# Will this change to a Trainium2 kernel pass its check?

The kernel runs 3 model parts in a row (falcon, hunyuan, whisper) on the 8 cores of one Trainium2 chip. It is written with Tile and Bass and kept as a source tree under src/, which a build step joins into one file. The check builds it, runs it in the instruction-level simulator with the race detector on, and compares the outputs with a reference. The source before the change passes.

## The change

~~~diff
--- a/src/common/layout.py
+++ b/src/common/layout.py
@@ -36,7 +36,7 @@
     wmod345=R0, p=R4, cpt=R4 + 4096, mix2=R4 + 7168, mix2T=R4 + 9984, q2=R4 + 12096, x2b=R4 + 13632, csq=R4 + 15744,
     qc=R5, cT=R5 + 3072, x2rows=R5 + 5184, rall=R5 + 8000, x2tok=R5 + 11072, cAll=R3,
     w_up=R1, part=R1 + 16896, w_down=R0, gate=R0 + 16896, hid=R0 + 22528,
-    t4=R4, o=R4 + 5632, xb=R4 + 7168, u3=R4 + 17856, recv=R2, outg=R2 + 16896,
+    t4=R4, o=R4 + 5632, xb=R4 + 7168, u3=R4 + 17856, recv0=R1 + 25344, outg0=R1 + 28160, recv=R2, outg=R2 + 16896,
 )
 EARLY = [(E1, R2 - 1568), (E2, E3)]
 HUNYUAN_KEPT = [(E3, SHARED[0])]
@@ -47,7 +47,7 @@
     xot=(1, 2), mxt=(3,), acc=(0, 1, 2),
     cacc=(0, 1), cs=(3, 4, 7, 3, 0, 1, 4, 7), css=(2,), ctp=(5,), cpv=(6,), m2t=(2,), coacc=(0, 1, 7),
     mean=(3,), var=(4,), gps=(6, 7, 6), bps=(5,), xps=(6, 7),
-    up=(0, 1, 2, 3, 4, 5), dn=(0, 1, 2, 3, 4, 0, 1, 2, 3, 4, 0, 1, 2, 3, 4, 0, 1, 0),
+    up=(0, 1, 2, 3, 4, 5), dn=(6, 7, 6, 0, 1, 2) + (0, 1) * 6,
 )
 WHISPER = dict(
     mem0=R2, mem1=R2 + 2560, mem2=R2 + 5120,
@@ -55,7 +55,7 @@
 )
 WHISPER_EARLY = [(E1, R2), (E2, E3), (R4 + 9280, R4 + 17856)]
 WHISPER_BESIDE = [(R3, E2), (R1 + 7680, R1 + 16896), (R5, R5 + 11072), (R4 + 17856, R0), (R0 + 31744, R5),
-                  (R1 + 25344, R3), (R0 + 16896, R0 + 22528)]
+                  (R0 + 16896, R0 + 22528), (R2 + 16896, R2 + 19712)]
 WHISPER_BEHIND = [(R1 + 16896, R1 + 25344), (R0 + 26368, R0 + 31744), (R0 + 12800, R0 + 16896), (R4, R4 + 9280),
                   (R2 + 12800, R2 + 16896), (R2 + 19712, R1)]
 WHISPER_KEPT = WHISPER_BESIDE + WHISPER_BEHIND
@@ -90,10 +90,11 @@
     ffn = _of(HUNYUAN, w_up=16896, part=8448, w_down=16896, gate=5632, hid=9216, t4=6336, xb=2112, u3=4608,
               recv=33792, cAll=16896, rall=3072, x2tok=2112)
     _apart("whisper's first weights beside hunyuan's ffn", ffn + HUNYUAN_KEPT + WHISPER_EARLY)
-    down = _of(HUNYUAN, part=8448, w_down=16896, hid=9216, t4=5632, o=2112, recv=33792, x2tok=2112)
+    down = _of(HUNYUAN, part=8448, w_down=16896, hid=9216, t4=5632, o=2112, recv0=5632, recv=16896, x2tok=2112)
+    down.append((R2 + 19712, R2 + 33792))
     down += _of(WHISPER, memT=7680)
     _apart("whisper's first stages beside hunyuan's down projection", down + HUNYUAN_KEPT + WHISPER_EARLY + WHISPER_BESIDE)
     late = _of(WHISPER, memT=7680, w_up=12800, w_down=12800, w_coO=2560, w_coC=1280)
-    outg = (HUNYUAN["outg"], HUNYUAN["outg"] + 2816)
+    outg = (HUNYUAN["outg0"], HUNYUAN["outg0"] + 2816)
     _apart("whisper's x beside its own tiles", late + WHISPER_KEPT + WHISPER_EARLY + [outg])
 
--- a/src/hunyuan/ffn.py
+++ b/src/hunyuan/ffn.py
@@ -63,7 +63,7 @@
             copy(nc, ACT, part[:, cols], d)
             if cols.stop == D:
                 how = dict(rearrange="R p (S n) -> S p R n", sizes={"n": SL})
-                k.exchange.broadcast(k.recv[tt][:], part[:], "down", **how)
+                k.exchange.broadcast(k.recv[tt][:], part[:], "down" if tt else "sent", **how)
         return out
     def tile(self, tt):
         with self.k.nc.named_scope(f"down_tile{tt}"):
@@ -79,7 +79,7 @@
             nc.vector.tensor_tensor(t4[:, 1, :], t4[:, 0, :], k.gsl[:], ALU.mult)
             nc.vector.tensor_tensor(o[:], t4[:, 1, :], k.x2tok[:, tt, :], ALU.add)
             if tt == 0:
-                k.outg[tt].share(k.exchange, o[:], "down")
+                k.outg[tt].share(k.exchange, o[:], "sent")
                 k.outg[tt].store(nc.sync, k.out[block(tt), :])
             else:
                 k.outg[tt].to_rank0(k.exchange, o[:], own=True, group="down")
--- a/src/hunyuan/plan.py
+++ b/src/hunyuan/plan.py
@@ -65,7 +65,9 @@
     k.rall = k.at("rall", [128, 8, OWN], F32)
     k.x2tok = k.at("x2tok", [128, NT, SL], BF)
     k.cAll = [k.at("cAll", [128, 8, KT, HALF], BF, plus=8448 * hf) for hf in range(2)]
-    k.exchange.open(Block([k.m345, *k.cAll, k.rall, k.x2tok], 7))
+    k.recv = [k.at("recv0", [128, 8, SL], BF)]
+    k.outg = [Rows(k.at("outg0", [128, 8, SL], BF))]
+    k.exchange.open(Block([k.m345, *k.cAll, k.rall, k.x2tok, k.recv[0], k.outg[0]], 9))
     k.x2T = k.xpT
     alloc_cross(k)
     q2 = [cq_group(k, 0)]
@@ -106,7 +108,7 @@
     turn_mix2(k, 8, KT)
     warm_pe(k, 1, 4)
     co_part(k, accs, 8, KT)
-def ffn_up(k, meanwhile, load_next):
+def ffn_up(k, down, meanwhile, load_next):
     nc = k.nc
     centre(k)
     meanwhile[0]()
@@ -129,10 +131,16 @@
     own_gate(k)
     load_next()
     up_first(k, {4: lambda: residual_rows(k)})
-    for ht in range(HT):
-        up_second(k, ht)
+    up_second(k, 0)
+    up_second(k, 1)
+    down.tile(0)
+    up_second(k, 2)
+    up_second(k, 3)
+    up_second(k, 4)
+    down.finish(0)
+    up_second(k, 5)
 def down_tiles(k):
-    k.recv = [k.at("recv", [128, 8, SL], BF, plus=2816 * i) for i in range(NT)]
-    k.outg = [Rows(k.at("outg", [128, 8, SL], BF, plus=2816 * i)) for i in range(NT)]
-    return [*k.recv, *k.outg]
+    k.recv += [k.at("recv", [128, 8, SL], BF, plus=2816 * i) for i in range(1, NT)]
+    k.outg += [Rows(k.at("outg", [128, 8, SL], BF, plus=2816 * i)) for i in range(1, NT)]
+    return [*k.recv[1:], *k.outg[1:]]
 
--- a/src/schedule.py
+++ b/src/schedule.py
@@ -24,12 +24,12 @@
     hunyuan.to_x1(h)
     hunyuan.to_x2(h, lambda: load_ahead(w))
     pieces = [lambda: turn_ahead(w, 0), lambda: [turn_ahead(w, f) for f in (1, 2)]]
-    hunyuan.ffn_up(h, pieces, load_next=lambda: load_whisper(w))
+    down = Down(h)
+    hunyuan.ffn_up(h, down, pieces, load_next=lambda: load_whisper(w))
     tiles = [*hunyuan.down_tiles(h), *whisper.receive_tiles(w)]
-    program.exchange.open(Block(tiles, 13 + 20))
+    program.exchange.open(Block(tiles, 11 + 20))
     whisper.take_rows(w, h.outg[0])
     whisper.start(w)
-    down = Down(h)
     whisper.to_x1(w, down)
     whisper.to_cross_mix(w, down)
     whisper.to_output(w)
--- a/src/whisper/plan.py
+++ b/src/whisper/plan.py
@@ -48,75 +48,71 @@
     k.bg = background(k)
     k.bg.units.update(down.units)
     run, warm = k.bg.run, lambda n, bank=4: keep_warm(k, n, bank)
-    down.tile(0)
     down.tile(1)
     k.lnA, out = feature_columns(k, k.rowsA, "lnA", "lnA", F32)
     out()
     qkv_bias(k)
-    down.finish(0)
     load_rest(k)
-    down.tile(2)
-    down.finish(1)
     more_constants(k)
-    down.tile(3)
     ln1_normalize(k)
-    run("D40 D41")
+    run("D20 D21")
     ln1_transpose(k)
-    run("D42")
+    run("D22")
     out = residual_columns(k)
     project_qkv(k, 0)
     project_qkv(k, 1)
     out()
-    down.finish(2)
+    down.finish(1)
     evacuate_qk(k)
     swap_c(k)
     project_qkv(k, 2)
     self_transposes(k)
-    run("k_bias K00")
+    run("D30")
     self_scores(k, 0)
     self_scores(k, 1)
     evacuate_v(k)
-    run("K01 D50")
+    run("D31 D32")
     self_softmax(k, 0)
     self_softmax(k, 1)
     self_mix_transpose(k, (0, 1))
     self_mix(k, (0, 1))
     gather_mixO(k)
-    run("D51 K10")
+    run("D40 D41")
+    down.finish(2)
     self_transposes_c(k)
-    run("D52")
+    run("D42")
     self_scores(k, 2)
-    run("K11 M0")
+    run("D50")
     self_softmax(k, 2)
-    run("K20")
+    run("D51")
     self_mix_transpose(k, (2,))
     self_mix(k, (2,))
     gather_mixC(k)
     row_tables(k)
     late_constants(k)
-    run("K21 T30 T31")
+    run("D52 k_bias K00 K01")
     down.finish(3)
     down.store(1, 2, 3)
-    run("own K30")
+    run("own K10")
     k.res1 = residual(k, k.xb, 4, 0, "res1")
-    o_projection(k, lambda: run("K31"), lambda: run("T40"))
+    o_projection(k, lambda: run("K11"), lambda: run("M0"))
 def to_cross_mix(k, down):
     bg, run, warm = k.bg, k.bg.run, lambda n, bank: keep_warm(k, n, bank)
-    run("norms T41")
+    run("norms K20")
     down.finish(4)
-    run("M2 K40")
+    run("T30 K21")
     fold_cq(k)
     down.finish(5)
     down.store(4, 5)
     bg.loads += late_weights(k)
-    run("K41 T50")
+    run("T31 T40")
     spread_cq(k)
-    run("T51")
+    run("K30 K31 M2")
     swap_k(k, 0, 4)
     down.settle()
-    run("v_bias K50")
+    run("T41 T50 T51")
     cross_q(k)
-    run("K51 M4", load=False)
+    run("K40 K41 K50 K51 M4 v_bias", load=False)
     swap_cq(k)
     cross_q_tiles(k)
     bg.settle()
~~~

## Review

The diff moves recv[0] and outg[0] of hunyuan to new offsets recv0 and outg0 and opens them earlier in src/hunyuan/plan.py. This look at src/common/layout.py is to find out which bases R0 to R5 and E1 to E3 have, and which tiles lie near R1 + 25344 and R1 + 28160.

~~~text
$ cat -n src/common/layout.py | sed -n '1,80p'
1	KB = 1024
2	END = 207 * KB + 512
3	SHARED = (209920, END)
4	FALCON = dict(
5	    w_up0=0, w_up1=16 * KB,
6	    x_late=0,
7	    h_in=16 * KB,
8	    w_o=32 * KB,
9	    mix_in=48 * KB,
10	    outbuf=32 * KB,
11	    own=76 * KB,
12	    h2=64 * KB,
13	    x2=80 * KB,
14	    mix_src=88 * KB,
15	    x=92 * KB, xn=100 * KB, h=108 * KB, w_qkv=124 * KB, v=148 * KB, ka=153 * KB, qa=161 * KB, pt=169 * KB,
16	    mix=181 * KB, junk=182 * KB,
17	    w_up2=92 * KB, w_up3=108 * KB, w_down1=124 * KB, w_down2=140 * KB, recv=156 * KB, part=168 * KB,
18	    rest=181 * KB,
19	)
20	FALCON_KEPT = [(189 * KB, SHARED[0])]
21	FALCON_BANKS = dict(acc=(0, 1), s0=(2,), s1=(3,), st=(4,), pv=(6, 7))
22	R4 = 0
23	R0 = R4 + 24640
24	R5 = R0 + 32768
25	E1 = R5 + 13824
26	R2 = E1 + 21440
27	R1 = R2 + 34144
28	R3 = R1 + 30976
29	E2 = R3 + 16896
30	E3 = E2 + 23904
31	HUNYUAN = dict(
32	    wmod01=R2, bm01r=R2 + 11264, wqkv=R2 + 16896, bqkvr=R2 + 28512, cond=R2 + 29568, hrows=R2 + 29920,
33	    bqkv=R2 - 1056, sq=R2 - 1568, ss=R2 - 1184, hT=R2, zn=R2 + 30048, wmod2=R3 + 9856, z=R3 + 5632,
34	    w_o=R1, w_cq=R0, w_co=R2, qT=R4, kT=R4 + 3072, V=R4 + 6144, pt=R4 + 8288, mix=R4 + 22112,
35	    memx=R3, wckv=R5 + 8192,
36	    wmod345=R0, p=R4, cpt=R4 + 4096, mix2=R4 + 7168, mix2T=R4 + 9984, q2=R4 + 12096, x2b=R4 + 13632, csq=R4 + 15744,
37	    qc=R5, cT=R5 + 3072, x2rows=R5 + 5184, rall=R5 + 8000, x2tok=R5 + 11072, cAll=R3,
38	    w_up=R1, part=R1 + 16896, w_down=R0, gate=R0 + 16896, hid=R0 + 22528,
39	    t4=R4, o=R4 + 5632, xb=R4 + 7168, u3=R4 + 17856, recv=R2, outg=R2 + 16896,
40	)
41	EARLY = [(E1, R2 - 1568), (E2, E3)]
42	HUNYUAN_KEPT = [(E3, SHARED[0])]
43	HUNYUAN_BANKS = dict(
44	    condT=(5,), modps=(6, 7, 3), b01ps=(5,), bqkvps=(6,), turnh=(4,), turnv=(0,),
45	    tp=(4, 5, 6, 7),
46	    se=(0, 1, 2, 0, 1, 5), s=(0, 1), st=(2, 4), row=(7,), pv=(6,),
47	    xot=(1, 2), mxt=(3,), acc=(0, 1, 2),
48	    cacc=(0, 1), cs=(3, 4, 7, 3, 0, 1, 4, 7), css=(2,), ctp=(5,), cpv=(6,), m2t=(2,), coacc=(0, 1, 7),
49	    mean=(3,), var=(4,), gps=(6, 7, 6), bps=(5,), xps=(6, 7),
50	    up=(0, 1, 2, 3, 4, 5), dn=(0, 1, 2, 3, 4, 0, 1, 2, 3, 4, 0, 1, 2, 3, 4, 0, 1, 0),
51	)
52	WHISPER = dict(
53	    mem0=R2, mem1=R2 + 2560, mem2=R2 + 5120,
54	    memT=R1, w_up=R0, w_down=R2, w_coO=R0 + 22528, w_coC=R0 + 25088,
55	)
56	WHISPER_EARLY = [(E1, R2), (E2, E3), (R4 + 9280, R4 + 17856)]
57	WHISPER_BESIDE = [(R3, E2), (R1 + 7680, R1 + 16896), (R5, R5 + 11072), (R4 + 17856, R0), (R0 + 31744, R5),
58	                  (R1 + 25344, R3), (R0 + 16896, R0 + 22528)]
59	WHISPER_BEHIND = [(R1 + 16896, R1 + 25344), (R0 + 26368, R0 + 31744), (R0 + 12800, R0 + 16896), (R4, R4 + 9280),
60	                  (R2 + 12800, R2 + 16896), (R2 + 19712, R1)]
61	WHISPER_KEPT = WHISPER_BESIDE + WHISPER_BEHIND
62	WHISPER_BANKS = dict(
63	    lnA=(5,), hT=(7, 5), b_qkv=(2,), xres=(3,), qk=(6,), v=(7,),
64	    qkT=(5,), qkcT=(7,), s=(6, 5, 7), sPT=(6,), smix=(5,),
65	    ahead=(2, 0, 1), memT=(0, 1), kv=(2, 3, 4), kv_late=(6, 7),
66	    x=(5, 6), gram=(7,),
67	    cqrows=(0,), cqgb=(5,), cq=(7,), cqT=(7,), cqcT=(5,),
68	    cs=(0, 3), PT=(0, 3, 1, 4), norm=(0,), co=(2,), coc=(5,),
69	    upgb=(4,), x2t=(7,), up=(0, 1, 2, 3, 4), dn=(7, 5, 0), ln3=(6,), red=(4,),
70	)
71	def _apart(what, spans):
72	    spans = sorted(spans)
73	    for (_, end), (start, _) in zip(spans, spans[1:]):
74	        assert end <= start, (what, end, start)
75	def _of(places, **sizes):
76	    return [(places[key], places[key] + size) for key, size in sizes.items()]
77	def check():
78	    for kept in (FALCON_KEPT, HUNYUAN_KEPT + EARLY, WHISPER_KEPT + WHISPER_EARLY):
79	        _apart("spans of a layer", kept + [SHARED])
80	    down = _of(FALCON, w_up0=32 * KB, outbuf=32 * KB, h2=12 * KB, own=3 * KB, x2=8 * KB, w_down1=32 * KB,
~~~

The bases are printed: R3 is R1 + 30976, so recv0 and outg0 (2816 bytes each from R1 + 25344) end at R3, where cAll begins. HUNYUAN places w_up and part in R1 too, and the diff's dn banks share banks 0, 1 and 2 with up. This look at src/hunyuan/ffn.py, from its two hunks, is to find out how up_second and down.tile use banks, tiles and the groups "down" and "sent".

~~~text
$ cat -n src/hunyuan/ffn.py | sed -n '1,80p'
1	from src.common.base import ALU, AXX, BF, ENG, F32, block
2	from src.common.evacuate import ACT, copy, gelu, hi_lo
3	from src.common.ordering import scoped
4	from src.common.tensor import accumulate
5	from src.common.topology import arms
6	from src.hunyuan.config import D, HALF, HT, KT, NT, SL
7	def alloc_ffn(k):
8	    k.hid = k.at("hid", [128, HT, NT, 128], BF)
9	    k.u3 = k.ring("u3", [128, 8, HALF], F32, 3)
10	    k.t4 = k.ring("t4", [128, 4, SL], F32, 2)
11	    k.o = k.ring("o", [128, SL], BF, NT)
12	@scoped
13	def prepare_up(k, k0, k1):
14	    nc = k.nc
15	    if k0 == 0:
16	        s3 = k.s3 = k.keep("s3", [128, KT, 2], BF)
17	        hi_lo(nc, s3[:, :, 0], s3[:, :, 1], k.modT[:, KT:2 * KT])
18	        k.bps = k.bank("bps", [128, HT, 2], F32)
19	        k.bup = k.keep("bup", [128, HT])
20	    for kt in range(k0, k1):
21	        w, s, last = k.wup.row(kt), k.s3[:, kt, :], kt == KT - 1
22	        accumulate(nc, [(k.bps[:, ht, :], w[:, block(ht)], s, ht == 0 and kt == 0, last) for ht in range(HT)])
23	        nc.vector.tensor_scalar(k.wup.row(kt), k.wup.row(kt), k.modT[:, 2 * KT + kt:2 * KT + kt + 1], None, ALU.mult)
24	    if k1 == KT:
25	        nc.vector.tensor_reduce(k.bup[:], k.bps[:], AXX, ALU.add)
26	        nc.vector.tensor_tensor(k.bup[:], k.bup[:], k.vecT[:, k.vcol["b_up"]:k.vcol["b_up"] + HT], ALU.add)
27	def up_matmul(k, up, hf, ht, kts=None):
28	    k.wup.stationary(k.nc, up[:], lambda kt: k.cAll[hf][:, :, kt, :], block(ht), kts)
29	def up_finish(k, up, hf, ht):
30	    nc = k.nc
31	    u = k.u3.next()
32	    nc.vector.tensor_tensor(u[:], up[:], k.rall[:, :, HALF * hf:HALF * hf + HALF], ALU.mult)
33	    dst = k.hid[:, ht, 3 * hf:3 * hf + 3, :].rearrange("p i (r j) -> p r i j", r=8)
34	    gelu(nc, dst, u[:].rearrange("p r (i j) -> p r i j", j=16), k.bup[:, ht:ht + 1])
35	@scoped
36	def up_first(k, meanwhile):
37	    ups = [k.bank("up", [128, 8, HALF], F32) for ht in range(HT)]
38	    for kt in range(KT):
39	        for ht in range(HT):
40	            up_matmul(k, ups[ht], 0, ht, [kt])
41	        if kt in meanwhile:
42	            meanwhile[kt]()
43	    for ht in range(HT):
44	        up_finish(k, ups[ht], 0, ht)
45	@scoped
46	def up_second(k, ht):
47	    up = k.bank("up", [128, 8, HALF], F32)
48	    up_matmul(k, up, 1, ht)
49	    up_finish(k, up, 1, ht)
50	class Down:
51	    def __init__(self, k):
52	        self.k, self.parts = k, {}
53	        self.units = {f"D{tt}{c}": (lambda tt=tt, c=c: self.chunk(tt, c)) for tt in range(NT) for c in range(3)}
54	    def chunk(self, tt, c):
55	        k, nc = self.k, self.k.nc
56	        if c == 0:
57	            at = ("part", 2816 * tt) if tt < 3 else ("recv", 2816 * (tt - 3))
58	            self.parts[tt] = k.at(at[0], [128, D], BF, "part", plus=at[1])
59	        part, cols = self.parts[tt], slice(512 * c, min(512 * c + 512, D))
60	        d = k.bank("dn", [128, 512], F32)[:, 0:cols.stop - cols.start]
61	        k.wdn.moving(nc, d, lambda ht: k.hid[:, ht, tt, :], cols)
62	        def out():
63	            copy(nc, ACT, part[:, cols], d)
64	            if cols.stop == D:
65	                how = dict(rearrange="R p (S n) -> S p R n", sizes={"n": SL})
66	                k.exchange.broadcast(k.recv[tt][:], part[:], "down", **how)
67	        return out
68	    def tile(self, tt):
69	        with self.k.nc.named_scope(f"down_tile{tt}"):
70	            for c in range(3):
71	                self.chunk(tt, c)()
72	    def finish(self, tt):
73	        k, nc = self.k, self.k.nc
74	        with nc.named_scope(f"down_finish{tt}"):
75	            r, o, t4 = k.recv[tt], k.o.next(), k.t4.next()
76	            nc.vector.tensor_tensor(t4[:], r[:, 0:4, :], r[:, 4:8, :], ALU.add)
77	            nc.vector.tensor_tensor(t4[:, 0:2, :], t4[:, 0:2, :], t4[:, 2:4, :], ALU.add)
78	            nc.vector.tensor_tensor(t4[:, 0, :], t4[:, 0, :], t4[:, 1, :], ALU.add)
79	            nc.vector.tensor_tensor(t4[:, 1, :], t4[:, 0, :], k.gsl[:], ALU.mult)
80	            nc.vector.tensor_tensor(o[:], t4[:, 1, :], k.x2tok[:, tt, :], ALU.add)
~~~

In src/hunyuan/ffn.py line 57, chunk places part for tt 0 to 2 at part and for tt 3 to 5 at recv + 0, 2816 and 5632; lines 60 and 66 take a dn bank and broadcast. From k.at, k.bank and exchange.open in these lines and the diff, this look is to find out where those and the group "sent" are defined and who calls them.

~~~text
$ grep -rnE 'def (at|bank|open|broadcast|share|to_rank0|store|keep|ring|release|settle|run|units|receive_tiles|take_rows|background|load_whisper|turn_ahead)\b|"sent"|"down"|class |exchange\.open|Rows\(' src
src/hunyuan/cross.py:41:    k.exchange.broadcast(k.Kall[0:E], k.kc[0:E], "sent", repeat="R p h k -> S p R h k")
src/hunyuan/cross.py:42:    k.exchange.broadcast(k.Vall[:], k.vc[:], "sent", repeat="R p t h e -> S p R t h e")
src/hunyuan/norm2.py:54:    k.exchange.broadcast(k.x2tok[:], k.x2rows[:], "sent", rearrange="R (t j) (S n) -> S (R j) t n", sizes={"j": 16, "n": SL})
src/hunyuan/plan.py:23:def take_rows(k, outbuf, stored):
src/hunyuan/plan.py:31:    k.exchange.open(Block([k.m2, k.Kall, k.Vall, *k.mixg, outbuf], 7))
src/hunyuan/plan.py:38:        k.exchange.broadcast(k.m2[:], part2[:], "sent", repeat="R p t -> S p R t")
src/hunyuan/plan.py:68:    k.exchange.open(Block([k.m345, *k.cAll, k.rall, k.x2tok], 7))
src/hunyuan/plan.py:104:    k.exchange.broadcast(k.m345[:], part345[:], "sent", repeat="R p t -> S p R t")
src/hunyuan/plan.py:114:        k.exchange.broadcast(k.cAll[0][:, :, k0:k1, :], k.cT[:, 0, k0:k1, :], "sent", repeat="R p m t -> S p R m t")
src/hunyuan/plan.py:116:    k.exchange.broadcast(k.rall[:], k.rstd[:], "sent", repeat="R p t -> S p R t")
src/hunyuan/plan.py:117:    k.exchange.broadcast(k.cAll[1][:], k.cT[:, 1, :, :], "sent", repeat="R p m t -> S p R m t")
src/hunyuan/plan.py:136:    k.outg = [Rows(k.at("outg", [128, 8, SL], BF, plus=2816 * i)) for i in range(NT)]
src/hunyuan/attention.py:66:        k.exchange.broadcast(k.mixg[hf][:], k.units[2 * hf]["mix"][:], "sent", alone=hf == 1,
src/hunyuan/ffn.py:50:class Down:
src/hunyuan/ffn.py:66:                k.exchange.broadcast(k.recv[tt][:], part[:], "down", **how)
src/hunyuan/ffn.py:82:                k.outg[tt].share(k.exchange, o[:], "down")
src/hunyuan/ffn.py:85:                k.outg[tt].to_rank0(k.exchange, o[:], own=True, group="down")
src/hunyuan/ffn.py:86:    def settle(self):
src/hunyuan/ffn.py:87:        self.k.exchange.settle("down")
src/hunyuan/ffn.py:88:    def store(self, *tts):
src/hunyuan/ahead.py:24:    def run(name, steps, deps, prio):
src/hunyuan/context.py:5:class Hunyuan(Context):
src/whisper/mlp.py:95:    k.drain.run("down", [k.hid, k.w_down.chunks[0][0]], last)
src/whisper/frames.py:19:def turn_ahead(k, f):
src/whisper/plan.py:18:def take_rows(k, rows):
src/whisper/plan.py:20:def receive_tiles(k):
src/whisper/plan.py:37:    k.OUT = Rows(k.keep("OUT", [T, NC, CW], BF))
src/whisper/background.py:7:def background(k):
src/whisper/context.py:7:class Whisper(Context):
src/schedule.py:13:def run(program):
src/schedule.py:29:    program.exchange.open(Block(tiles, 13 + 20))
src/common/evacuate.py:24:class Drain:
src/common/evacuate.py:31:    def run(self, name, reads, parts):
src/common/handover.py:3:class Rows:
src/common/handover.py:8:    def share(self, exchange, src, group=None):
src/common/handover.py:10:    def to_rank0(self, exchange, src, lanes=reaching, cut=slice(None), **how):
src/common/handover.py:14:    def store(self, queue, out, first=0, count=NC, cut=slice(None)):
src/common/arena.py:4:class Arena:
src/common/arena.py:15:    def bank(self, name, shape, dtype, bank):
src/common/arena.py:17:class Frame:
(88 lines in all)
~~~

The grep showed chunk's part and the broadcasts and opens in src/hunyuan and src/schedule.py, but the list stopped at 40 lines before common's exchange, planner or context. From exchange.open in the diff and class Hunyuan(Context), this look is to find out where src/common defines open, settle, broadcast and the bank and place calls.

~~~text
$ grep -rnE '^class |^    def |^def ' src/common
src/common/evacuate.py:3:def copy(nc, engine, out, in_):
src/common/evacuate.py:5:def shift(nc, engine, out, in_, bias):
src/common/evacuate.py:9:def scale_shift(nc, engine, out, in_, scale, bias):
src/common/evacuate.py:13:def scale(nc, engine, out, in_, factor):
src/common/evacuate.py:17:def gelu(nc, out, in_, bias):
src/common/evacuate.py:19:def spread(col, n):
src/common/evacuate.py:21:def hi_lo(nc, hi, lo, x):
src/common/evacuate.py:24:class Drain:
src/common/evacuate.py:25:    def __init__(self, tc):
src/common/evacuate.py:27:    def _sem(self, engine):
src/common/evacuate.py:31:    def run(self, name, reads, parts):
src/common/handover.py:3:class Rows:
src/common/handover.py:4:    def __init__(self, tile):
src/common/handover.py:6:    def __getitem__(self, key):
src/common/handover.py:8:    def share(self, exchange, src, group=None):
src/common/handover.py:10:    def to_rank0(self, exchange, src, lanes=reaching, cut=slice(None), **how):
src/common/handover.py:12:    def view(self, width, first=0, count=NC, tokens=slice(None)):
src/common/handover.py:14:    def store(self, queue, out, first=0, count=NC, cut=slice(None)):
src/common/base.py:12:def block(i, n=1):
src/common/base.py:14:def bytes_of(shape, dtype):
src/common/arena.py:4:class Arena:
src/common/arena.py:5:    def __init__(self, tc, stack):
src/common/arena.py:9:    def _name(self, name):
src/common/arena.py:12:    def tile(self, name, shape, dtype, offset):
src/common/arena.py:15:    def bank(self, name, shape, dtype, bank):
src/common/arena.py:17:class Frame:
src/common/arena.py:18:    def __init__(self, arena, spans):
src/common/arena.py:20:    def take(self, size):
src/common/arena.py:26:    def tile(self, name, shape, dtype):
src/common/arena.py:28:class Ring:
src/common/arena.py:29:    def __init__(self, arena, name, shape, dtype, offset=0, n=1, banks=None):
src/common/arena.py:33:    def next(self):
src/common/arena.py:38:class Turns:
src/common/arena.py:39:    def __init__(self, tiles):
src/common/arena.py:41:    def next(self):
src/common/arena.py:44:class Memory:
src/common/arena.py:45:    def __init__(self, arena, places, kept, banks, **frames):
src/common/arena.py:50:    def at(self, key, shape, dtype, name=None, plus=0):
src/common/arena.py:52:    def keep(self, name, shape, dtype, frame=None):
src/common/arena.py:54:    def frame(self, name):
(180 lines in all)
~~~

The grep before this one showed Rows at src/common/handover.py line 3 and the def lines of its share and to_rank0, but not their bodies. The diff lists for whisper a changed order in src/whisper/plan.py, where line 18 takes rows and line 20 receives tiles. This look at that file is to find out which tiles whisper opens, and what order its stages take.

~~~text
$ cat -n src/whisper/plan.py | sed -n '1,60p'
1	from src.common.base import BF, F32, NC
2	from src.common.handover import Rows
3	from src.whisper.background import background, swap_k, swap_v
4	from src.whisper.config import CW, D, HF, NF, NK, T, TC
5	from src.whisper.context import core_registers, keep_warm
6	from src.whisper.cross_attn import (
7	    co_projection, cross_mix, cross_norm, cross_out, cross_q, cross_q_tiles, cross_qc_tile, cross_scores,
8	    cross_softmax, cross_spread, cross_transpose, fold_cq, gather_cmix, spread_cq, swap_cq,
9	)
10	from src.whisper.loads import late_weights, load_rest
11	from src.whisper.mlp import exchange_partials, final_residual, fold_up, gather_output, mlp, reduce_columns
12	from src.whisper.project import o_projection, residual, residual_columns
13	from src.whisper.self_attn import (
14	    gather_mixC, gather_mixO, evacuate_qk, evacuate_v, ln1_normalize, ln1_transpose, project_qkv, self_mix,
15	    self_mix_transpose, self_scores, self_softmax, self_transposes, self_transposes_c, swap_c,
16	)
17	from src.whisper.vectors import constants, feature_columns, late_constants, more_constants, qkv_bias, row_tables
18	def take_rows(k, rows):
19	    k.x = rows.view(D, tokens=slice(0, T))
20	def receive_tiles(k):
21	    k.qkc_in = k.keep("qkc_in", [T, 2, 32], BF)
22	    k.cqc = k.keep("cqc", [T, 64], BF)
23	    k.MO = k.keep("MO", [128, NC, T], BF)
24	    k.MC = k.keep("MC", [128, 2, T], BF)
25	    k.X1 = k.keep("X1", [128, NK, T], BF)
26	    k.kx = k.keep("kx", [128, HF], BF)
27	    k.kco = k.keep("kco", [128, HF], BF)
28	    k.kcr = k.keep("kcr", [128, HF], BF)
29	    k.vr = k.keep("vr", [128, NF, 192], BF)
30	    k.vo = k.keep("vo", [128, NF, 128], BF)
31	    k.CO = k.keep("CO", [128, NC, T], BF)
32	    k.CM = k.keep("CM", [64, NC, TC], BF)
33	    k.X2 = k.keep("X2", [128, NK, T], BF)
34	    k.ST1 = k.keep("ST1", [T, NC, 2])
35	    k.ST2 = k.keep("ST2", [T, NC, 2])
36	    k.Y3 = k.keep("Y3", [128, NK * T], BF)
37	    k.OUT = Rows(k.keep("OUT", [T, NC, CW], BF))
38	    shared = [
39	        k.qkc_in, k.cqc, k.MO, k.MC, k.X1, k.kx, k.kcr, k.vr, k.vo, k.CO, k.CM, k.X2, k.ST1, k.ST2, k.Y3, k.OUT,
40	    ]
41	    k.first += [t[:] for t in shared if t is not k.OUT]
42	    return shared
43	def start(k):
44	    k.nc.scalar.preload_act_table_set("natural_log_exp_and_others")
45	    core_registers(k)
46	    constants(k)
47	def to_x1(k, down):
48	    k.bg = background(k)
49	    k.bg.units.update(down.units)
50	    run, warm = k.bg.run, lambda n, bank=4: keep_warm(k, n, bank)
51	    down.tile(0)
52	    down.tile(1)
53	    k.lnA, out = feature_columns(k, k.rowsA, "lnA", "lnA", F32)
54	    out()
55	    qkv_bias(k)
56	    down.finish(0)
57	    load_rest(k)
58	    down.tile(2)
59	    down.finish(1)
60	    more_constants(k)
~~~

src/common/arena.py holds Memory with at and keep, and whisper's plan keeps 17 tiles in frames, 16 of them opened as shared; the diff removes a frame span of 5632 bytes, (R1 + 25344, R3), and adds another of 2816, (R2 + 16896, R2 + 19712). The definition list stopped before the exchange. From exchange.open and settle in the diff, this look is to find out which src/common files define open, broadcast, settle and their counts.

~~~text
$ grep -rnE 'def (open|settle|broadcast|share|to_rank0|__init__|_?count|expect|plan|assign)\b|class (Block|Exchange|Planner|Plan|Program)|\.group|"sent"|settled|groups' src/common
src/common/evacuate.py:25:    def __init__(self, tc):
src/common/handover.py:4:    def __init__(self, tile):
src/common/handover.py:8:    def share(self, exchange, src, group=None):
src/common/handover.py:10:    def to_rank0(self, exchange, src, lanes=reaching, cut=slice(None), **how):
src/common/arena.py:5:    def __init__(self, tc, stack):
src/common/arena.py:18:    def __init__(self, arena, spans):
src/common/arena.py:29:    def __init__(self, arena, name, shape, dtype, offset=0, n=1, banks=None):
src/common/arena.py:39:    def __init__(self, tiles):
src/common/arena.py:45:    def __init__(self, arena, places, kept, banks, **frames):
src/common/stream.py:11:    def __init__(self, tc):
src/common/constants.py:5:    def __init__(self, nc, arena):
src/common/vectors.py:5:    def __init__(self, k, title, vectors):
src/common/weights.py:9:    def __init__(self, k, key, src, n, cols, per=None, whole=False, plus=0, name=None, frame=None):
src/common/exchange.py:6:class Block(NamedTuple):
src/common/exchange.py:19:    def __init__(self, slot):
src/common/exchange.py:24:class Exchange:
src/common/exchange.py:25:    def __init__(self, tc, stack):
src/common/exchange.py:32:    def open(self, block):
src/common/exchange.py:35:        opened = self.tc.collective(replica_groups=CHIP, sems=block.slots, shared_outs=[t[:] for t in block.tiles])
src/common/exchange.py:37:        self.slots, self.groups = list(self.cc.sems), {}
src/common/exchange.py:40:            for name in self.groups:
src/common/exchange.py:49:        if name not in self.groups:
src/common/exchange.py:50:            self.groups[name] = Group(self.slot())
src/common/exchange.py:51:        return self.groups[name], dict(local_sem=self.groups[name].slot)
src/common/exchange.py:52:    def broadcast(self, out, src, group=None, alone=False, **pattern):
src/common/exchange.py:93:        def plan(rank):
src/common/exchange.py:99:    def to_rank0(self, place, src, lanes=reaching, group=None, own=False, then=None, engines=()):
src/common/exchange.py:102:        def plan(rank):
src/common/exchange.py:112:    def settle(self, name):
src/common/exchange.py:113:        group = self.groups[name]
src/common/exchange.py:123:            self._settled(group, due[0], every)
src/common/exchange.py:127:                self._settled(group, due[rank], sources[rank])
src/common/exchange.py:128:    def _settled(self, group, count, aps):
src/common/context.py:10:class Program:
src/common/context.py:11:    def __init__(self, tc, ins, outs, stack):
src/common/context.py:22:    def __init__(self, program, name, out, memory):
src/common/norms.py:5:    def __init__(self, partials, sums):
src/common/topology.py:27:    def __init__(self):
src/common/planner.py:11:    def __init__(self, name, ways, deps, prio, opens, closes, lag, seq, pace):
src/common/planner.py:18:    def __init__(self, make):
(46 lines in all)
~~~

The grep showed Exchange in src/common/exchange.py lines 24 to 128, with open replacing the slots and groups at line 37, and settle reading groups by name. This look there is to find out what open does with an unsettled group "sent", and how each broadcast spends a slot.

~~~text
$ cat -n src/common/exchange.py | sed -n '1,80p'
1	from concourse import bass
2	from contextlib import ExitStack
3	from typing import NamedTuple, Sequence
4	from src.common.base import CHIP, NC
5	from src.common.topology import address_of, arms, mask_of, reaching
6	class Block(NamedTuple):
7	    tiles: list
8	    slots: int
9	class Move(NamedTuple):
10	    lanes: Sequence
11	    pieces: list
12	    @staticmethod
13	    def of(lanes, src, to):
14	        return Move(lanes, [(src, to)])
15	def arrivals(plan, rank):
16	    moves = [move for sender in range(NC) for move in plan(sender)]
17	    return sum(len(m.lanes) for m in moves if any(to == rank for _, dsts in m.pieces for to, _ in dsts))
18	class Group:
19	    def __init__(self, slot):
20	        self.slot, self.due, self.sources = slot, dict.fromkeys(range(NC), 0), {r: [] for r in range(NC)}
21	    def sent(self, rank, count, aps):
22	        self.due[rank] += count
23	        self.sources[rank] += aps
24	class Exchange:
25	    def __init__(self, tc, stack):
26	        self.tc, self.nc = tc, tc.nc
27	        self.cc = self.block = None
28	        stack.push(self._leave)
29	    def _leave(self, failed, *_):
30	        if failed is None:
31	            self.close()
32	    def open(self, block):
33	        self.close()
34	        self.block = ExitStack()
35	        opened = self.tc.collective(replica_groups=CHIP, sems=block.slots, shared_outs=[t[:] for t in block.tiles])
36	        self.cc = self.block.enter_context(opened)
37	        self.slots, self.groups = list(self.cc.sems), {}
38	    def close(self):
39	        if self.block is not None:
40	            for name in self.groups:
41	                self.settle(name)
42	            self.block.close()
43	        self.block = None
44	    def slot(self):
45	        return self.slots.pop(0)
46	    def _group(self, name):
47	        if name is None:
48	            return None, {}
49	        if name not in self.groups:
50	            self.groups[name] = Group(self.slot())
51	        return self.groups[name], dict(local_sem=self.groups[name].slot)
52	    def broadcast(self, out, src, group=None, alone=False, **pattern):
53	        slot = self.slot()
54	        group, local = self._group(group)
55	        count = self.cc.remote_dma_broadcast_einops(out, src, remote_sem=slot, **pattern, **local)
56	        for rank in range(NC) if group else ():
57	            group.sent(rank, self.nc.gpsimd.remote_dma_broadcast_local_sem_inc, [src])
58	        self.cc.wait_inc(slot, count, acquire=[out], block_collective=alone)
59	    def send(self, slot, plan, group=None, then=None, engines=()):
60	        group, local = self._group(group)
61	        seen = set()
62	        for arm, rank in arms(self.tc, *engines):
63	            taken, moves, sources = 0, [], []
64	            for lanes, pieces in plan(rank):
65	                mask = mask_of(lanes)
66	                assert not mask & taken, (rank, lanes)
67	                taken |= mask
68	                aimed = []
69	                for src, dsts in pieces:
70	                    to = [(dst, address_of(arm, core, lanes)) for core, dst in dsts]
71	                    aimed.append(([src], [bass.Dst(dst, rid=pa.rid, pnc=pa.pnc, write_sem=slot.sem) for dst, pa in to]))
72	                    sources.append(src)
73	                if len(aimed) == 1:
74	                    moves.append(bass.RemoteDMATransfer(dma_engine_mask=mask, srcs=aimed[0][0], dsts=aimed[0][1]))
75	                else:
76	                    how = dict(pieces=aimed, alu_op=bass.HOSTGEN_ALU_COPY)
77	                    moves.append(bass.RemoteDMATransfer(dma_engine_mask=mask, **how))
78	            if moves:
79	                self.cc.remote_dma_fused(moves, **local)
80	            if rank not in seen and group:
~~~

Exchange.open closes the old block by settling its groups; each broadcast pops a slot that it gives to cc.wait_inc (line 58), and the first one of a named group pops one more for the group. The changed src/whisper/plan.py passes new unit orders such as D52 k_bias K00 K01 to bg.run. This look at src/whisper/background.py, where the import shows background, is to find out what the K, T and M units depend on and which banks they take.

~~~text
$ cat -n src/whisper/background.py | sed -n '1,80p'
1	from src.common.base import ALU, BF, F32, block
2	from src.common.evacuate import ACT, DVE, copy, shift
3	from src.common.planner import Background
4	from src.whisper.config import HF, NF, NK
5	from src.whisper.frames import AHEAD, alloc_frames, turn_frames
6	from src.whisper.vectors import vector_units
7	def background(k):
8	    clash = lambda pending, name: pending[:1] == "T" and name[0] not in "TD" and pending[1] == name[1]
9	    return Background(k.stream, kv_units(k), clash, lambda: k.last)
10	def kv_units(k):
11	    nc = k.nc
12	    alloc_frames(k)
13	    k.kn = k.keep("kn", [128, 2 * HF], BF)
14	    k.vn = k.keep("vn", [128, NF, 320], BF)
15	    k.b_ckf = k.keep("b_ckf", [128, 3])
16	    k.kv = "kv"
17	    def transpose(f, half):
18	        def unit():
19	            pt = k.bank("memT", [128, 5, 128], BF)
20	            dst = turn_frames(k, f, half, pt)
21	            return lambda: copy(nc, (DVE, ACT)[half], dst, pt[:])
22	        return unit
23	    def k_heads(f, n):
24	        cell = {}
25	        dst, bias = k.kn[:, block(NF * n + f)], k.b_ckf[:, n : n + 1]
26	        cols = slice(192 * n, 192 * n + 128)
27	        def multiply(half):
28	            of_mem = lambda a: k.memT[f][:, a, :]
29	            k.last = k.w_ck.stationary(nc, cell["ps"][:], of_mem, cols, range(5 * half, 5 * half + 5))
30	        def first():
31	            cell["ps"] = k.bank(k.kv, [128, 128], F32)
32	            multiply(0)
33	        def second():
34	            multiply(1)
35	            ps = cell["ps"]
36	            return lambda: shift(nc, (DVE, ACT)[n], dst, ps[:], bias)
37	        def whole():
38	            first()
39	            return second()
40	        return first, second, whole
41	    def k_middle(f):
42	        def unit():
43	            ps = k.bank(k.kv, [128, 128], F32)
44	            for a in range(NK):
45	                for b in range(2):
46	                    nc.tensor.matmul(
47	                        ps[64 * b : 64 * b + 64, :], lhsT=k.w_ck.row(a)[:, 128:192], rhs=k.memT[f + b][:, a, :],
48	                        start=a == 0, stop=a == NK - 1,
49	                    )
50	            def out():
51	                for b in range(2):
52	                    half = slice(64 * b, 64 * b + 64)
53	                    shift(nc, ACT, k.kco[0:64, block(f + b)], ps[half, :], k.b_ckf[half, 2:3])
54	            return out
55	        return unit
56	    def v_block(f):
57	        cell = {}
58	        def first():
59	            cell["ps"] = ps = k.bank(k.kv, [128, 320], F32)
60	            k.last = k.w_cv.moving(nc, ps[:], lambda a: k.memT[f][:, a, :], ts=range(0, 5))
61	        def second():
62	            ps = cell["ps"]
63	            k.last = k.w_cv.moving(nc, ps[:], lambda a: k.memT[f][:, a, :], ts=range(5, NK))
64	            return lambda: nc.vector.tensor_tensor(out=k.vn[:, f, :], in0=ps[:], in1=k.b_cvb[:], op=ALU.add)
65	        return [first, second]
66	    k_bias, norms, own, v_bias = vector_units(k)
67	    units = dict(k_bias=k_bias, norms=norms, own=own, v_bias=v_bias)
68	    for f in range(NF):
69	        v = v_block(f)
70	        for n in range(2):
71	            if f >= AHEAD:
72	                units[f"T{f}{n}"] = transpose(f, n)
73	            for part, unit in zip(("a", "b", ""), k_heads(f, n)):
74	                units[f"K{f}{n}{part}"] = unit
75	            units[f"V{f}{n}"] = v[n]
76	        if f % 2 == 0:
77	            units[f"M{f}"] = k_middle(f)
78	    return units
79	def swap_k(k, lo, hi):
80	    at = block(lo, hi - lo)
~~~

Line 37 of src/common/exchange.py empties the groups at each open, so "sent" of the earlier block and "down" of the later one never meet. The diff adds recv[0] and outg[0] to the open in src/hunyuan/plan.py line 68. This look there is to find out what ran before it, which tiles lie beside it, and what ffn_up does ahead of down.tile(0).

~~~text
$ cat -n src/hunyuan/plan.py | sed -n '56,135p'
56	    turn_mix(k, 1)
57	    for g in range(0, KT, 4):
58	        o_group(k, g)
59	def to_x2(k, load_next):
60	    nc = k.nc
61	    k.rstd = k.keep("rstd", [128, OWN])
62	    k.qc = k.at("qc", [E, H, OWN], BF)
63	    k.cT = k.at("cT", [128, 2, KT, HALF], BF)
64	    k.x2rows = k.at("x2rows", [OWN, D], BF)
65	    k.rall = k.at("rall", [128, 8, OWN], F32)
66	    k.x2tok = k.at("x2tok", [128, NT, SL], BF)
67	    k.cAll = [k.at("cAll", [128, 8, KT, HALF], BF, plus=8448 * hf) for hf in range(2)]
68	    k.exchange.open(Block([k.m345, *k.cAll, k.rall, k.x2tok], 7))
69	    k.x2T = k.xpT
70	    alloc_cross(k)
71	    q2 = [cq_group(k, 0)]
72	    b0 = k.vcol["b_co"]
73	    nc.vector.tensor_tensor(k.x1T[:], k.x1T[:], spread(k.vecT[:, b0:b0 + KT], OWN), ALU.add)
74	    q2.append(cq_group(k, 1))
75	    cq_norm(k, 0, q2[0])
76	    q2.append(cq_group(k, 2))
77	    cq_norm(k, 1, q2[1])
78	    p, pt = [cross_scores(k, 0)], []
79	    q2.append(cq_group(k, 3))
80	    cq_norm(k, 2, q2[2])
81	    p.append(cross_scores(k, 1))
82	    pt.append(cross_turn(k, 0, p[0]))
83	    wm345, plan_m345 = plan_wmod(k, "wmod345", 33 * 128, 33 * 128)
84	    k.wup = Weight(k, "w_up", rows_apart(k.ins["w_up"]), KT, HID, 3)
85	    k.stream.after_arrival("wm345", [*plan_m345, *k.wup.loads()], k.Vall[:])
86	    p.append(cross_scores(k, 2))
87	    cross_values(k, 0, pt[0])
88	    cq_norm(k, 3, q2[3])
89	    pt.append(cross_turn(k, 1, p[1]))
90	    p.append(cross_scores(k, 3))
91	    cross_values(k, 1, pt[1])
92	    pt.append(cross_turn(k, 2, p[2]))
93	    warm_pe(k, 2, 2)
94	    turn_mix2(k, 0, 5)
95	    cross_values(k, 2, pt[2])
96	    pt.append(cross_turn(k, 3, p[3]))
97	    accs = [k.bank("coacc", [128, 4, OWN], F32) for _ in range(3)]
98	    co_part(k, accs, 0, 5)
99	    load_next()
100	    cross_values(k, 3, pt[3])
101	    turn_mix2(k, 5, 8)
102	    part345 = k.keep("part345", [128, 33])
103	    mod_matvec(k, wm345, k.cols, part345[:])
104	    k.exchange.broadcast(k.m345[:], part345[:], "sent", repeat="R p t -> S p R t")
105	    co_part(k, accs, 5, 8)
106	    turn_mix2(k, 8, KT)
107	    warm_pe(k, 1, 4)
108	    co_part(k, accs, 8, KT)
109	def ffn_up(k, meanwhile, load_next):
110	    nc = k.nc
111	    centre(k)
112	    meanwhile[0]()
113	    for k0, k1 in ((0, 3), (3, KT)):
114	        k.exchange.broadcast(k.cAll[0][:, :, k0:k1, :], k.cT[:, 0, k0:k1, :], "sent", repeat="R p m t -> S p R m t")
115	    deviation(k)
116	    k.exchange.broadcast(k.rall[:], k.rstd[:], "sent", repeat="R p t -> S p R t")
117	    k.exchange.broadcast(k.cAll[1][:], k.cT[:, 1, :, :], "sent", repeat="R p m t -> S p R m t")
118	    k.wdn = Weight(k, "w_down", rows_apart(k.ins["w_down"]), HT, D, 2)
119	    k.stream.after_arrival("w_down", k.wdn.loads(), k.rall[:])
120	    nc.scalar.preload_act_table(ACTF.Gelu_apprx_tanh)
121	    alloc_ffn(k)
122	    mod_finish(k, k.m345[:, :, 0:2 * KT], k.modT[:, KT:3 * KT], k.vecT[:, KT:3 * KT])
123	    prepare_up(k, 0, KT)
124	    mod_finish(k, k.m345[:, :, 2 * KT:3 * KT], k.modT[:, 3 * KT:4 * KT], k.vecT[:, 3 * KT:4 * KT])
125	    split_gate(k)
126	    meanwhile[1]()
127	    for g in (0, 4, 8):
128	        gate_rows(k, g)
129	    own_gate(k)
130	    load_next()
131	    up_first(k, {4: lambda: residual_rows(k)})
132	    for ht in range(HT):
133	        up_second(k, ht)
134	def down_tiles(k):
135	    k.recv = [k.at("recv", [128, 8, SL], BF, plus=2816 * i) for i in range(NT)]
~~~

The diff runs K30 K31 M2 directly before swap_k(k, 0, 4); src/whisper/background.py lines 50 to 54 show that M2 returns its kco evacuation as out, and the file imports Background from src/common/planner.py. This look there is to find out when run emits a returned out, and whether the last one is left pending.

~~~text
$ cat -n src/common/planner.py | sed -n '85,150p'
85	                users.setdefault(d, []).append(o)
86	            if pending:
87	                waits[o] = len(pending)
88	            else:
89	                avail.append(o)
90	        self.ops = []
91	        while avail:
92	            o, eng, start = self._pick(avail)
93	            avail.remove(o)
94	            for tag in o.opens:
95	                turn = self.turn[tag]
96	                held[o, tag], self.slots[tag][turn] = turn, None
97	                self.turn[tag] = (turn + 1) % len(self.slots[tag])
98	            cost, emit = o.ways[eng]
99	            o.engine, o.end = eng, start + cost
100	            self.clock[eng] = o.end
101	            self.log.append((start, o.end, eng, o.name))
102	            o.last = emit()
103	            if o.pace:
104	                wait_for(self.tc, o.last, o.pace.last, "pacing")
105	            for opener, tag in o.closes:
106	                assert (opener, tag) in held, f"planner: {o.name} closes {opener.name}, which holds no bank"
107	                self.slots[tag][held.pop((opener, tag))] = o.end + SEM_US
108	            for u in users.get(o, ()):
109	                waits[u] -= 1
110	                if not waits[u]:
111	                    del waits[u]
112	                    avail.append(u)
113	        assert not waits, "planner: unreachable ops, such as " + next(iter(waits)).name
114	def in_order(words, jobs):
115	    for word in words.split():
116	        jobs[word[0]](*map(int, word[1:]))
117	class Background:
118	    def __init__(self, stream, units, clash, mark):
119	        self.stream, self.units, self.clash, self.mark = stream, units, clash, mark
120	        self.evacuate, self.pending = None, ""
121	        self.loads = []
122	    def run(self, names, load=True):
123	        for name in names.split():
124	            assert not self.clash(self.pending, name), (self.pending, name)
125	            after = self.units.pop(name)()
126	            self.settle()
127	            self.evacuate, self.pending = after, name
128	            if self.loads and load:
129	                self.stream.behind([self.loads.pop(0)], self.mark())
130	    def settle(self):
131	        if self.evacuate:
132	            self.evacuate()
133	        self.evacuate, self.pending = None, ""
~~~

Lines 66 to 78 of src/whisper/background.py show the units, and the reordered lists in the diff name those which lines 46 to 54 tie to memT[f + b]. Line 79 starts swap_k(k, lo, hi), cut off in that reading. This look is to find out whether swap_k settles a pending out and whether it reads kco for the frames M2 writes.

~~~text
$ cat -n src/whisper/background.py | sed -n '79,120p'
79	def swap_k(k, lo, hi):
80	    at = block(lo, hi - lo)
81	    def moves(par):
82	        other = (1 - par) * NF
83	        return [
84	            (1, [(k.kx[:, at], k.kn[:, block(other + lo, hi - lo)]), (k.kcr[0:64, at], k.kco[0:64, at])])
85	        ]
86	    k.exchange.pair(moves, "local")
87	def swap_v(k, lo, hi):
88	    tiles = range(lo, hi)
89	    def moves(par):
90	        own, other = (0, 192) if par == 0 else (192, 0)
91	        to_sibling = [(k.vr[:, f, 0:128], k.vn[:, f, other : other + 128]) for f in tiles]
92	        to_sibling += [(k.vr[:, f, 128:192], k.vn[:, f, 128:192]) for f in tiles]
93	        return [(1, to_sibling), (0, [(k.vo[:, f, :], k.vn[:, f, own : own + 128]) for f in tiles])]
94	    k.exchange.pair(moves, "local")
~~~

Background.run emits a unit's out one unit later, in settle, so M2's out stays pending when swap_k sends kco for frames 0 to 3; swap_k settles nothing in lines 79 to 86. This look in lib/concourse follows from that read of kco blocks 2 and 3 ahead of their write: does Tile or the simulator report an unwritten read, and at which stage?

~~~text
$ grep -rnE '[Uu]ninit|unwritten|never written|not (been )?written|before (it (is|was) )?(written|any write)|[Rr]ead.before.write|stale read' lib/concourse
(library or docs, not printed)
~~~

The grep showed at lib/concourse/bass_interp_rust.pyi lines 453 to 462 an uninitialized-read check, on by default, that raises for bytes unwritten or another tensor's. With M2's out pending at swap_k, the remaining question is whether the check on the changed kernel reports that read. Frame capacity after the loss of a 5632-byte span and the gain of a 2816-byte one stays open, since tile sizes were not read.

## Verdict

1. The change runs down.tile(0) and finish(0) inside ffn_up, moves recv0 and outg0 to R1 + 25344 and R1 + 28160, and reorders the background units.
2. Memory: recv0 and outg0 end at R1 + 30976 = R3, where cAll begins. The part of tt 4 reuses recv[1] after finish(1), and that of tt 5 reuses recv[2] after finish(2). Earlier occupants of R1 + 25344 and R2 + 0, and the frame's fit after losing 5632 and gaining 2816 bytes, were not closed by lines read; open, weighed as less likely.
3. Slots: the early block gains one broadcast and one share, 7 to 9; the later block loses these two, 33 to 31. Exchange.open settles and empties the groups, so "sent" and "down" stay apart.
4. hid for tt 0 is written by up_first (ffn.py 33 and 43-44), ahead of down.tile(0).
5. Greatest risk: M2 returns its kco copies as out (background.py 50-54). Background.run (planner.py 125-127) emits out only after the next unit's body, or in settle. Before, K40, K41, T50 and T51 followed M2, so its out was emitted before swap_k. Now run("K30 K31 M2") is directly followed by swap_k(k, 0, 4), which sends kco blocks 0 to 3 (line 84) without settling. Blocks 2 and 3 are sent before M2 writes them. Tile likely orders the later write behind the send. kco is not in the shared list of whisper/plan.py 38-41, so no opened tile covers it. The simulator raises on such bytes: bad read.

Forecast: bad read.

## The check

~~~text
tile_stack_falcon_hunyuan_whisper.py: 52 modules, 3563 lines
E   concourse.bass_interp.WorkerFailure: Worker process crashed during simulation: 3 (exit code 1), 6 (exit code 1)
E   Worker 3 raised RuntimeError: Attempt to read data for sbuf tensor kco_724_13360 (id: 422) accessed memory that's potentially conflicting with
E     - cAll_557_11907 (debug: Some(OpDebugInfo(OpDebugInfoData { op_name: None, tensorizer_id: None, filename: Some("tile_stack_falcon_hunyuan_whisper.py"), lineno: Some(136), bass_funcname: Some("common_arena__Arena.tile"), kernel_name: Some("test_tile_stack_falcon_hunyuan_whisper:timed_kernel"), 
E    [len(self.mem_ids) = 534]
E   caused by RuntimeError: in instruction I-17208: OpDebugInfo(OpDebugInfoData { op_name: None, tensorizer_id: None, filename: Some("tile_stack_falcon_hunyuan_whisper.py"), lineno: Some(391), bass_funcname: Some("common_exchange__Exchange.send"), kernel_name: Some("test_tile_stack_falcon_hunyuan_whisper:timed_kernel"), 
E   (The other workers' errors are in this exception's `raised`, and on stderr.)
1 failed
~~~

## Finding the cause

The check reports a read of kco, sent in Exchange.send, meeting bytes of cAll, on worker 3; worker 6 crashed too, but its error is not printed. This matches swap_k sending kco ahead of M2's pending out. This look at the changed src/whisper/plan.py, whose to_cross_mix calls it, is to find out the printed lines around swap_k and whether settle is called there.

~~~text
$ cat -n src/whisper/plan.py | sed -n '84,145p'
84	    self_scores(k, 2)
85	    run("D50")
86	    self_softmax(k, 2)
87	    run("D51")
88	    self_mix_transpose(k, (2,))
89	    self_mix(k, (2,))
90	    gather_mixC(k)
91	    row_tables(k)
92	    late_constants(k)
93	    run("D52 k_bias K00 K01")
94	    down.finish(3)
95	    down.store(1, 2, 3)
96	    run("own K10")
97	    k.res1 = residual(k, k.xb, 4, 0, "res1")
98	    o_projection(k, lambda: run("K11"), lambda: run("M0"))
99	def to_cross_mix(k, down):
100	    bg, run, warm = k.bg, k.bg.run, lambda n, bank: keep_warm(k, n, bank)
101	    run("norms K20")
102	    down.finish(4)
103	    run("T30 K21")
104	    fold_cq(k)
105	    down.finish(5)
106	    down.store(4, 5)
107	    bg.loads += late_weights(k)
108	    run("T31 T40")
109	    spread_cq(k)
110	    run("K30 K31 M2")
111	    swap_k(k, 0, 4)
112	    down.settle()
113	    run("T41 T50 T51")
114	    cross_q(k)
115	    run("K40 K41 K50 K51 M4 v_bias", load=False)
116	    swap_cq(k)
117	    cross_q_tiles(k)
118	    bg.settle()
119	    swap_k(k, 4, 6)
120	    k.kv = "kv_late"
121	    k.res2 = residual(k, k.x1f, 5, 2, "res2", more=6)
122	    run("V00 V01 V10 V11")
123	    bg.settle()
124	    swap_v(k, 0, 2)
125	    cross_scores(k, 0)
126	    cross_qc_tile(k)
127	    cross_softmax(k, 0)
128	    def value(f, load=True):
129	        run("V%d0 V%d1" % (f, f), load=load)
130	        bg.settle()
131	        swap_v(k, f, f + 1)
132	    value(2)
133	    cross_scores(k, 1)
134	    cross_softmax(k, 1)
135	    k.nc.scalar.preload_act_table_set("gelu_apprx_tanh_and_others")
136	    value(3)
137	    value(4, load=False)
138	    cross_norm(k, 0)
139	    value(5, load=False)
140	    cross_transpose(k, 0, 0)
141	    cross_transpose(k, 1, 0)
142	    cross_transpose(k, 0, 1)
143	    cross_transpose(k, 1, 1)
144	    warm(1, 6)
145	    cross_mix(k, [(g, f) for g in range(2) for f in range(4)] + [(0, 4), (1, 4)])
~~~

The check's output names kco as the read tensor and Exchange.send as the instruction's function. From that name, this look over src is to find out the complete list of lines that write or read kco, and so whether any writer besides M2's unit could fill blocks 2 and 3.

~~~text
$ grep -rnE 'kco|swap_k\(|bg\.settle|M2|k_middle' src
src/hunyuan/attention.py:75:    in_order("E00 R1 M200 E01 M210 M201 E02 M211 M202 E10 M212 V00 R2 M300 E11 V01 M310 M301 E12 M311 V02", jobs)
src/whisper/cross_attn.py:74:            parts = [((k.QA, k.QB)[j], k.kn[:, bass.ds(k.k_at + at, hi - lo)]), (k.QC, k.kco[:, at : at + hi - lo])]
src/whisper/plan.py:27:    k.kco = k.keep("kco", [128, HF], BF)
src/whisper/plan.py:110:    run("K30 K31 M2")
src/whisper/plan.py:111:    swap_k(k, 0, 4)
src/whisper/plan.py:118:    bg.settle()
src/whisper/plan.py:119:    swap_k(k, 4, 6)
src/whisper/plan.py:123:    bg.settle()
src/whisper/plan.py:130:        bg.settle()
src/whisper/vectors.py:31:    for t in (k.kco, k.kcr):
src/whisper/background.py:41:    def k_middle(f):
src/whisper/background.py:53:                    shift(nc, ACT, k.kco[0:64, block(f + b)], ps[half, :], k.b_ckf[half, 2:3])
src/whisper/background.py:77:            units[f"M{f}"] = k_middle(f)
src/whisper/background.py:79:def swap_k(k, lo, hi):
src/whisper/background.py:84:            (1, [(k.kx[:, at], k.kn[:, block(other + lo, hi - lo)]), (k.kcr[0:64, at], k.kco[0:64, at])])
~~~

The read showed no settle between run("K30 K31 M2") at line 110 and swap_k(k, 0, 4) at line 111, though lines 118 and 123 settle before other swaps. The grep over src lists line 53 of background.py as M2's kco write and vectors.py line 31 as a loop over kco and kcr, not read. Does settling M2's out before line 111 make the check pass?

The message names a read of kco in Exchange.send that meets cAll's bytes. In src/whisper/plan.py the change put run("K30 K31 M2") at line 110 directly ahead of swap_k(k, 0, 4) at line 111. M2's kco write (src/whisper/background.py line 53) lies in the out that it returns. Background.run (src/common/planner.py lines 125 to 127) keeps that out pending until the next unit's body or a settle. swap_k sends kco blocks 0 to 3 (background.py line 84), so blocks 2 and 3 go out while they still hold an earlier tensor's bytes. The out comes with T41, at line 113. Before the change M2 ran earlier, K40, K41, T50 and T51 followed it, and its out was emitted ahead of swap_k.

~~~diff
--- a/src/whisper/plan.py
+++ b/src/whisper/plan.py
@@ -108,6 +108,7 @@
     run("T31 T40")
     spread_cq(k)
     run("K30 K31 M2")
+    bg.settle()
     swap_k(k, 0, 4)
     down.settle()
     run("T41 T50 T51")
~~~

With M2's out emitted before swap_k(k, 0, 4), kco blocks 2 and 3 are written ahead of the send, and the check likely passes. The frame capacity raised no error in the first build, so no memory failure is expected.

~~~text
tile_stack_falcon_hunyuan_whisper.py: 52 modules, 3564 lines
Relative error of output 0 in the simulator: 4.741e-03
Relative error of output 1 in the simulator: 5.486e-03
Relative error of output 2 in the simulator: 7.072e-03
1 passed
~~~

## Why

In src/whisper/plan.py the change put run("K30 K31 M2") directly before swap_k(k, 0, 4). M2 returns its write of kco as an out, and Background.run in src/common/planner.py holds that out until the next unit's body has run or settle is called. So swap_k's send of kco blocks 0 to 3 was emitted before M2's write of blocks 2 and 3. The check failed on a read of kco in Exchange.send that met bytes of cAll. With bg.settle() as the one line added between the two, the check passed, which bears out this cause. Here the send failed with M2's out still pending; it held where later units (before the change) or a settle (in the version that passed) had that out emitted before swap_k.

Read before the verdict: src/common/layout.py:1-80, src/hunyuan/ffn.py:1-80, src/whisper/plan.py:1-60, src/common/exchange.py:1-80, src/whisper/background.py:1-80, src/hunyuan/plan.py:56-135, src/common/planner.py:85-150, src/whisper/background.py:79-120.
